# Will this change to a Trainium2 kernel pass its check?

The kernel runs 3 model parts in a row (tinyllama, hgrn, minicpm2) on the 8 cores of one Trainium2 chip. It is written with Tile and Bass and kept as a source tree under src/, which a build step joins into one file. The check builds it, runs it in the instruction-level simulator with the race detector on, and compares the outputs with a reference. The source before the change passes.

## The change

~~~diff
--- a/src/hgrn/ffn_out.py
+++ b/src/hgrn/ffn_out.py
@@ -12,6 +12,8 @@
     cx.hold(nc.vector, m, s.x1[i])
     s.y1[i] = cx.dve.tick(nc.vector.tensor_tensor(p.y1[i][:], bank.f[:, 0:OWN], p.x1[:, i, :], ALU.add))
     cx.arena.wide.give(bank, s.y1[i])
-def send_rows(cx, s, i):
+def send_y0(cx, s, i):
+    s.y0all[i] = cx.exchange.gather(f"y0r{i}", s.p.y0all[i][:], s.p.y0[i][:], s.y0[i])
+def send_y1(cx, s, i):
     s.y1all[i] = cx.exchange.gather(f"y1r{i}", s.p.y1all[i][:], s.p.y1[i][:], s.y1[i])
 
--- a/src/schedule.py
+++ b/src/schedule.py
@@ -22,6 +22,7 @@
         with cx.critical("decode_attention"):
             decode_attention(cx, h, m)
         store_prompt(cx, h)
+        tc.no_sync_barrier()
         with cx.critical("decode_feed_forward"):
             decode_feed_forward(cx, m)
         cx.nc.sync.dma_start(out=outs[2][:, :], in_=m.p.y2all[:].rearrange("p c n -> p (c n)"))
@@ -38,7 +39,7 @@
     t.x1all, t.y0T, h.mixed, h.x1all, h.parts, m.seen = {}, {}, {}, {}, {}, {}
     rotary = lambda: t_weights.rotary(cx, t.p)
     t.mixed = {}
-    order = [*tl[:6], rotary, *tl[6:-3], gate(t.x1all, 1), *tl[-3:], *hl, *ml[:2], gate(h.x1all, 2), *ml[2:]]
+    order = [*tl[:6], rotary, *tl[6:-3], gate(t.x1all, 1), *tl[-3:], *hl[:-1], gate(t.y0T, 0), hl[-1], *ml[:2], gate(h.x1all, 1), *ml[2:4], gate(m.seen, "x"), *ml[4:]]
     cx.stream = Stream(cx, order)
     t.p = t_plan.plan(cx)
     h.p = h_plan.plan(cx, t.p)
@@ -91,8 +92,7 @@
     m_weights.shape_rotary(cx, m.p)
     run(ins[2])
     run(outs[0], outs[1])
-    step(t.ends[0])
-    weave(outs[2], t.ends[0])
+    weave(outs[2], pause(2), t.ends[0])
     run(t.ends[1])
 def recurrence(cx, t, h):
     three = range(3)
@@ -113,12 +113,15 @@
 def recurrence_feed_forward(cx, h):
     ins = [h_in.ffn_in(cx, h, i) for i in range(3)]
     weave(ins[0], pause(4), h.x1s[2])
+    h_out.send_y0(cx, h, 0)
     run(h_out.ffn_out(cx, h, 0, 1, *cx.exchange.ends("s1")))
     run(ins[1])
+    h_out.send_y0(cx, h, 1)
     run(h_out.ffn_out(cx, h, 1, 0, *cx.exchange.ends("s2")))
     h_out.finish(cx, h, 0)
+    h_out.send_y0(cx, h, 2)
     run(ins[2])
-    h_out.send_rows(cx, h, 0)
+    h_out.send_y1(cx, h, 0)
     run(h_out.ffn_out(cx, h, 2, 1, *cx.exchange.ends("half0")))
     cx.stream.free("h_wd", cx.pe.now())
 def decode_attention(cx, h, m):
@@ -133,8 +136,8 @@
     m_project.clear_queries(cx, m)
     run(keys)
     m_warm.warm_up(cx, m, 6)
-    h_out.send_rows(cx, h, 1)
-    h_out.send_rows(cx, h, 2)
+    h_out.send_y1(cx, h, 1)
+    h_out.send_y1(cx, h, 2)
     m_project.project(cx, m)
     m_warm.warm_up(cx, m, 4)
     m_scores.scores(cx, m)
--- a/src/tinyllama/ffn_out.py
+++ b/src/tinyllama/ffn_out.py
@@ -26,5 +26,4 @@
     out = turn_out(cx, y, 256, p.y0m[i], s.vectors.col("h_g_a", 2), end, s.vectors.ready)
     stat = squares(cx, p.junk[:, 0:NEXT], y[:, 0:NEXT], p.y0m[i][:].bitcast(F32)[:, 128:129], end)
     s.y0T[i] = cx.exchange.gather(f"y0t{i}", s.next.y0T[i][:], p.y0m[i][:], out, stat)
-    s.y0all[i] = cx.exchange.gather(f"y0r{i}", s.next.y0all[i][:], y[:])
 
~~~

## Review

The diff reorders src/schedule.py, adds a barrier before decode_feed_forward and renames send_rows to send_y1 beside a new send_y0, which takes over the y0r gather from src/tinyllama/ffn_out.py. Reading the schedule around the hunks: how are gate, the stream order and the plans set up?

~~~text
$ cat -n src/schedule.py | sed -n '1,80p'
1	from types import SimpleNamespace
2	from src.common.consts import Consts
3	from src.common.context import Context
4	from src.common.order import pause, run, step, weave
5	from src.common.pipes import warm
6	from src.common.stream import Gate, Stream
7	from src.common.vectors import Vectors, own_rows
8	from src.hgrn import ffn_in as h_in, ffn_out as h_out, gates as h_gates, output as h_output, plan as h_plan, weights as h_weights
9	from src.minicpm2 import cache as m_cache, entry as m_entry, ffn as m_ffn, output as m_output, plan as m_plan, project as m_project, scores as m_scores, values as m_values, warm as m_warm, weights as m_weights
10	from src.tinyllama.config import NEXT, NEXT_D
11	from src.tinyllama import attend as t_attend, entry as t_entry, ffn_in as t_in, ffn_out as t_out, output as t_output, plan as t_plan, project as t_project, weights as t_weights
12	def build(tc, ins, outs):
13	    cx = Context(tc, ins, outs)
14	    with cx.stack:
15	        t, h, m = states(cx)
16	        with cx.critical("prompt"):
17	            prompt(cx, t, h, m)
18	        with cx.critical("recurrence"):
19	            recurrence(cx, t, h)
20	        with cx.critical("recurrence_feed_forward"):
21	            recurrence_feed_forward(cx, h)
22	        with cx.critical("decode_attention"):
23	            decode_attention(cx, h, m)
24	        store_prompt(cx, h)
25	        with cx.critical("decode_feed_forward"):
26	            decode_feed_forward(cx, m)
27	        cx.nc.sync.dma_start(out=outs[2][:, :], in_=m.p.y2all[:].rearrange("p c n -> p (c n)"))
28	def states(cx):
29	    t, h, m = SimpleNamespace(), SimpleNamespace(), SimpleNamespace()
30	    ti, hi, mi = cx.inputs("tinyllama"), cx.inputs("hgrn"), cx.inputs("minicpm2")
31	    cx.consts = Consts(cx)
32	    names, pieces = own_rows(h_weights.vectors(hi) + m_weights.vectors(mi))
33	    t.vectors = h.vectors = m.vectors = Vectors(cx, "late", names, pieces, cx.nc.gpsimd)
34	    t.own = Vectors(cx, "own_g", ["g", "g+"], t_weights.own_pieces(cx, ti), cx.nc.gpsimd)
35	    t.gains = Vectors(cx, "gains", range(16), t_weights.gain_pieces(ti), cx.nc.scalar, step=4)
36	    gate = lambda d, i: Gate(lambda: d.get(i))
37	    tl, hl, ml = t_weights.loads(cx, ti), h_weights.loads(hi), m_weights.loads(mi)
38	    t.x1all, t.y0T, h.mixed, h.x1all, h.parts, m.seen = {}, {}, {}, {}, {}, {}
39	    rotary = lambda: t_weights.rotary(cx, t.p)
40	    t.mixed = {}
41	    order = [*tl[:6], rotary, *tl[6:-3], gate(t.x1all, 1), *tl[-3:], *hl, *ml[:2], gate(h.x1all, 2), *ml[2:]]
42	    cx.stream = Stream(cx, order)
43	    t.p = t_plan.plan(cx)
44	    h.p = h_plan.plan(cx, t.p)
45	    m.p = m_plan.plan(cx, h.p)
46	    for s, names in ((t, "r hT projected turned v qkT p_read pT_read attended mixT x1 x1_turned hid parts down y0 y0all"), (h, "s x1 x1_turned hid y1 y1all")):
47	        for n in names.split():
48	            setattr(s, n, {})
49	    t.glu_done, t.next = None, h.p
50	    h.y0all, h.y0T, h.y0, h.trailed, h.done, h.gate_free = t.y0all, t.y0T, t.y0, [None, None], [None, None], [None, None]
51	    m.keys = {}
52	    return t, h, m
53	def prompt(cx, t, h, m):
54	    three = range(3)
55	    t.vectors.clear()
56	    cx.stream.advance()
57	    cx.consts.identity()
58	    t.gains.load()
59	    cx.consts.masks()
60	    cx.exchange.open()
61	    t.gains.turn()
62	    for i in three:
63	        t_entry.entry(cx, t, i)
64	    t_weights.shape_rotary(cx, t.p)
65	    t.own.load()
66	    t_weights.own_columns(cx, t.p)
67	    t.vectors.load(t.vectors.cleared)
68	    h_weights.bias(cx, h.p)
69	    m_weights.rotary(cx, m.p)
70	    projects, attends, outputs, x1s, ins, outs, t.ends = ([f(cx, t, i) for i in three] for f in (t_project.project, t_attend.attend, t_output.output, t_output.finish, t_in.ffn_in, t_out.ffn_out, t_out.finish))
71	    warm(cx, 8, t.p.hT[0][:, 0:4, :].rearrange("p k t -> p (k t)"), *t.hT[0])
72	    step(*projects[:2])
73	    run(projects[0])
74	    step(projects[2])
75	    run(projects[1])
76	    weave(attends[0], projects[2])
77	    step(attends[1], attends[1])
78	    run(outputs[0], attends[1])
79	    t.vectors.turn()
80	    t.own.turn()
~~~

Lines 41 and 50 show that the stream order carries the gates that the diff changes and that h.y0all and h.y0 alias t.y0all and t.y0, while weave and pause were not shown here. Following the hunks further down this file: where are send_y0's gather, its readers and m.seen placed in the later phases?

~~~text
$ cat -n src/schedule.py | sed -n '80,159p'
80	    t.own.turn()
81	    step(attends[2], attends[2])
82	    run(outputs[1])
83	    step(x1s[0])
84	    weave(attends[2], x1s[0])
85	    run(outputs[2])
86	    step(x1s[1])
87	    t_in.join_columns(cx, t)
88	    weave(ins[0], x1s[1], pause(5), x1s[2])
89	    run(ins[1])
90	    h_weights.forget_bias(cx, h)
91	    m_weights.shape_rotary(cx, m.p)
92	    run(ins[2])
93	    run(outs[0], outs[1])
94	    step(t.ends[0])
95	    weave(outs[2], t.ends[0])
96	    run(t.ends[1])
97	def recurrence(cx, t, h):
98	    three = range(3)
99	    h.glu_done, h.trail_free = t.glu_done, [t.down[2]]
100	    h_gates.join_columns(cx, h)
101	    gates, h.x1s = ([f(cx, h, i) for i in three] for f in (h_gates.gates, h_output.finish))
102	    part = cx.exchange.ends("part")
103	    run(gates[0])
104	    step(t.ends[2])
105	    weave(gates[1], t.ends[2])
106	    h.msg_free, h.flow_free = cx.exchange.ends("y0"), [t.y0[2]]
107	    run(h_output.output(cx, h, 0, 0, *part))
108	    run(gates[2])
109	    run(h_output.output(cx, h, 1, 1, *part))
110	    step(h.x1s[0])
111	    weave(h_output.output(cx, h, 2, 0, *cx.exchange.ends("s0")), h.x1s[0])
112	    run(h.x1s[1])
113	def recurrence_feed_forward(cx, h):
114	    ins = [h_in.ffn_in(cx, h, i) for i in range(3)]
115	    weave(ins[0], pause(4), h.x1s[2])
116	    run(h_out.ffn_out(cx, h, 0, 1, *cx.exchange.ends("s1")))
117	    run(ins[1])
118	    run(h_out.ffn_out(cx, h, 1, 0, *cx.exchange.ends("s2")))
119	    h_out.finish(cx, h, 0)
120	    run(ins[2])
121	    h_out.send_rows(cx, h, 0)
122	    run(h_out.ffn_out(cx, h, 2, 1, *cx.exchange.ends("half0")))
123	    cx.stream.free("h_wd", cx.pe.now())
124	def decode_attention(cx, h, m):
125	    keys = m_cache.turn_keys(cx, m)
126	    for _ in range(5):
127	        step(keys)
128	    h_out.finish(cx, h, 1)
129	    h_out.finish(cx, h, 2)
130	    m.y1, m.early_free, m.hidden_free = h.y1[2], [h.x1[2]], cx.pe.now()
131	    m_entry.entry(cx, m)
132	    m.seen["x"] = m.xall
133	    m_project.clear_queries(cx, m)
134	    run(keys)
135	    m_warm.warm_up(cx, m, 6)
136	    h_out.send_rows(cx, h, 1)
137	    h_out.send_rows(cx, h, 2)
138	    m_project.project(cx, m)
139	    m_warm.warm_up(cx, m, 4)
140	    m_scores.scores(cx, m)
141	    m_warm.warm_up(cx, m, 10)
142	    m_values.values(cx, m)
143	    m_warm.warm_up(cx, m, 16)
144	    arrived(cx, [*h.p.y0all, *h.p.y1all], [*h.y0all.values(), *h.y1all.values(), m.mixall])
145	def decode_feed_forward(cx, m):
146	    m_output.output(cx, m)
147	    m_warm.warm_up(cx, m, 14)
148	    m_ffn.ffn_in(cx, m)
149	    m_warm.warm_up(cx, m, 12)
150	    m_ffn.ffn_out(cx, m)
151	    cx.exchange.finish()
152	    arrived(cx, [m.p.y2all], [m.y2all])
153	def arrived(cx, tiles, marks):
154	    sp = cx.nc.sync
155	    cx.hold(sp, *marks)
156	    sp.clobber_nop([sp.lower_ap(t[:]) for t in tiles])
157	def store_prompt(cx, h):
158	    sp, (y0, y1, _) = cx.nc.sync, cx.outs
159	    for i in range(3):
~~~

The diff puts send_y0 into recurrence_feed_forward (lines 113-123 before the change), and lines 124-144 show line 144 waiting on h.y0all marks, and m.seen set at line 132; this file holds no gather itself. Following cx.exchange.gather and the y0 tiles of the diff across src: who writes, reads and waits on y0, y0m, y0all, and what defines gather and ends?

~~~text
$ grep -rnE 'y0|y1all|def gather|def ends|exchange\.|parts\b|seen|class Exchange|trail_free|flow_free|msg_free' src
src/minicpm2/output.py:18:    s.x1all = cx.exchange.gather("x13", p.xall[1][:], p.xm[1][:], end, stat)
src/minicpm2/values.py:34:    s.mixall = cx.exchange.gather("mix3", p.mixall[:], p.mix[:].rearrange("p g i c -> p (g i c)"), end)
src/minicpm2/plan.py:12:    p.hall = tile("parts", "hall3", [120, 8, 4 * N], at=0)
src/minicpm2/plan.py:13:    p.y2all = tile("parts", "y2all", [N, 8, OWN], at=1536)
src/minicpm2/ffn.py:28:    s.hall = cx.exchange.gather("hid3", p.hall[:], p.hT[:], end)
src/minicpm2/ffn.py:39:    s.y2all = cx.exchange.gather("y2", p.y2all[:], p.y2[:], end)
src/minicpm2/entry.py:24:    s.xall = cx.exchange.gather("x3", p.xall[0][:], p.xm[0][:], end, stat)
src/schedule.py:38:    t.x1all, t.y0T, h.mixed, h.x1all, h.parts, m.seen = {}, {}, {}, {}, {}, {}
src/schedule.py:46:    for s, names in ((t, "r hT projected turned v qkT p_read pT_read attended mixT x1 x1_turned hid parts down y0 y0all"), (h, "s x1 x1_turned hid y1 y1all")):
src/schedule.py:50:    h.y0all, h.y0T, h.y0, h.trailed, h.done, h.gate_free = t.y0all, t.y0T, t.y0, [None, None], [None, None], [None, None]
src/schedule.py:60:    cx.exchange.open()
src/schedule.py:99:    h.glu_done, h.trail_free = t.glu_done, [t.down[2]]
src/schedule.py:102:    part = cx.exchange.ends("part")
src/schedule.py:106:    h.msg_free, h.flow_free = cx.exchange.ends("y0"), [t.y0[2]]
src/schedule.py:111:    weave(h_output.output(cx, h, 2, 0, *cx.exchange.ends("s0")), h.x1s[0])
src/schedule.py:116:    run(h_out.ffn_out(cx, h, 0, 1, *cx.exchange.ends("s1")))
src/schedule.py:118:    run(h_out.ffn_out(cx, h, 1, 0, *cx.exchange.ends("s2")))
src/schedule.py:122:    run(h_out.ffn_out(cx, h, 2, 1, *cx.exchange.ends("half0")))
src/schedule.py:132:    m.seen["x"] = m.xall
src/schedule.py:144:    arrived(cx, [*h.p.y0all, *h.p.y1all], [*h.y0all.values(), *h.y1all.values(), m.mixall])
src/schedule.py:151:    cx.exchange.finish()
src/schedule.py:158:    sp, (y0, y1, _) = cx.nc.sync, cx.outs
src/schedule.py:161:        sp.dma_start(out=y0[rows, 0:NEXT_D].rearrange("t (c n) -> t c n", c=8), in_=h.p.y0all[i][:, :, 0:NEXT])
src/schedule.py:162:        sp.dma_start(out=y0[rows, NEXT_D:].rearrange("t (c n) -> t c n", c=8), in_=h.p.y0all[i][:, :, NEXT:])
src/schedule.py:163:        sp.dma_start(out=y1[rows, :], in_=h.p.y1all[i][:].rearrange("p c n -> p (c n)"))
src/common/norm.py:12:def gathered_root(cx, cols, every, slots, width, n, *after):
src/common/norm.py:15:    parts = every[0:n].rearrange("p c f -> p (c f)").bitcast(F32).rearrange("p (c f) -> p f c", f=pitch)[:, pitch - 1, 0:slots]
src/common/norm.py:17:    m = cx.dve.tick(nc.vector.tensor_reduce(cols[:, 0:1], parts, AX.X, ALU.add))
src/common/reduce.py:26:    return cx.exchange.scatter(name, every[:], stage[:].rearrange("p c n -> p (c n)"), *ends)
src/common/reduce.py:27:def add_parts(cx, every, rows, arrived):
src/common/arena.py:9:    "parts": 12288,
src/common/exchange.py:3:class Exchange:
src/common/exchange.py:7:    def gather(self, name, every, mine, *after):
src/common/exchange.py:23:    def ends(self, *kinds):
src/tinyllama/ffn_out.py:3:from src.common.reduce import add_parts, groups_of, send_partial
src/tinyllama/ffn_out.py:13:    s.parts[i] = yield from send_partial(cx, f"part{i}", p.stage[slot], p.parts[i], groups_of(NEXT, REST), hid, rows, *here, s.hid[i], s.attended[2], *cx.exchange.ends("mix"))
src/tinyllama/ffn_out.py:20:    bank, m = add_parts(cx, p.parts[i], slice(0, T), s.parts[i])
src/tinyllama/ffn_out.py:21:    y = p.y0[i]
src/tinyllama/ffn_out.py:23:    s.y0[i] = end = cx.dve.tick(nc.vector.tensor_tensor(y[:], bank.f[:, 0:256], p.x1[:, i, :], ALU.add))
src/tinyllama/ffn_out.py:26:    out = turn_out(cx, y, 256, p.y0m[i], s.vectors.col("h_g_a", 2), end, s.vectors.ready)
(72 lines in all)
~~~

The grep named src/common/exchange.py with gather at line 7 and ends at line 23, aliases of y0 at schedule line 50 and a writer at src/tinyllama/ffn_out.py line 23; it stopped at 40 of 72 lines. Read exchange.py: which semaphores, buffers, queues and name-matching kinds does a gather depend on, now that y0r is issued later?

~~~text
$ cat -n src/common/exchange.py | sed -n '1,80p'
1	from src.common.order import Mark
2	from src.common.types import F32, I32
3	class Exchange:
4	    ARRIVALS = 16
5	    def __init__(self, cx):
6	        self.cx, self.sent = cx, []
7	    def gather(self, name, every, mine, *after):
8	        return self._send(name, every, mine, after, repeat="R p f -> S p R f")
9	    def scatter(self, name, every, mine, *after):
10	        return self._send(name, every, mine, after, rearrange="R p (S f) -> S p R f")
11	    def _send(self, name, every, mine, after, **pattern):
12	        cx, pool = self.cx, self.cx.nc.gpsimd
13	        arrived, done = (cx.tc.alloc_semaphore(f"{name}_{end}") for end in ("in", "out"))
14	        cx.hold(pool, *after)
15	        pool.remote_dma_broadcast_einops(every.bitcast(I32), mine.bitcast(I32), remote_sem=arrived, local_sem=done, **pattern)
16	        end = Mark(done, pool.remote_dma_broadcast_local_sem_inc)
17	        self.sent.append((name, end))
18	        return Mark(arrived, self.ARRIVALS)
19	    def open(self):
20	        cx, t = self.cx, self.cx.consts.minus_half
21	        every = cx.arena.tile("const", "hello", [128, 8, 1], F32)
22	        self.opened = self.gather("hello", every[:], t[:], cx.consts.half_ready)
23	    def ends(self, *kinds):
24	        return [end for name, end in self.sent if name.startswith(kinds)]
25	    def finish(self):
26	        self.cx.hold(self.cx.nc.gpsimd, self.opened, *self.ends(""))
~~~

Exchange lines 23-24 list sends made so far, so ends("y0") at schedule line 106 no longer contains the y0r sends that the diff moves to later; msg_free may lose their end. Following t.next = h.p at schedule line 49 and its h_plan: where do y0, y0all and their neighbours lie?

~~~text
$ cat -n src/hgrn/plan.py | sed -n '1,60p'
1	from types import SimpleNamespace
2	from src.common.types import F32
3	def plan(cx, before):
4	    tile, three, arena = cx.arena.tile, range(3), cx.arena
5	    p = SimpleNamespace(junk=before.junk, glu=before.glu, row=before.row, y0=before.y0)
6	    p.b_f, p.b_o = tile("const", "b_f2", [128, 2], F32), tile("const", "b_o2", [128, 192])
7	    p.cols = tile("const", "cols2", [128, 16], F32)
8	    p.y0T = [tile("entry", f"y0T{i}", [128, 8, 258], at=4128 * i) for i in three]
9	    p.y0all = [tile("mix", f"y0all{i}", [128, 8, 256], at=4096 * i) for i in three]
10	    p.mixed = [tile("parts", f"mixed2_{i}", [128, 8, 192], at=4096 * i) for i in three]
11	    p.x1all = [tile("entry", f"x1all2_{i}", [128, 8, 258], at=4128 * i) for i in three]
12	    p.parts = [tile("parts", f"parts2_{i}", [128, 8, 192], at=4096 * i) for i in three]
13	    p.y1all = [tile("entry", f"y1all{i}", [128, 8, 192], at=3072 * i) for i in three]
14	    p.gate = tile("work", "gate_a", [128, 3, 128], F32, at=8192), tile("work", "gate_b", [64, 3, 128], F32, at=9728)
15	    p.soft = tile("work", "soft_a", [128, 3, 128], F32, at=11264), tile("work", "soft_b", [64, 3, 128], F32, at=12800)
16	    p.hid = [tile("work", f"hid2_{i}", [128, 512], at=at) for i, at in enumerate((6144, 7168, 14336))]
17	    p.stage = [tile("work", f"stage_h{i}", [128, 8, 192], at=3072 * i) for i in range(2)]
18	    arena.reuse("early", 13312)
19	    p.trail = [tile("early", f"trail{i}", [128, 2, 128], F32) for i in range(2)]
20	    p.sm = [tile("early", f"sm{i}", [128, 256]) for i in three]
21	    p.xb = [tile("early", f"xb2_{i}", [128, 192]) for i in range(2)]
22	    arena.reuse("early", 17920)
23	    p.x1m = [tile("early", f"x1m2_{i}", [128, 258]) for i in three]
24	    arena.reuse("flow")
25	    p.x1 = tile("flow", "x1_2", [128, 3, 192], F32)
26	    p.res = tile("flow", "res2", [128, 3, 192], F32)
27	    p.y1 = [tile("flow", f"y1_{i}", [128, 192]) for i in three]
28	    return p
~~~

The y0r source is y, which src/tinyllama/ffn_out.py line 21 takes from t.p.y0[i], allotted by t_plan at schedule line 43: at which bytes do t.p.y0 and its neighbours lie?

~~~text
$ cat -n src/tinyllama/plan.py | sed -n '1,60p'
1	from types import SimpleNamespace
2	from src.common.types import F32
3	def plan(cx):
4	    tile, three = cx.arena.tile, range(3)
5	    p = SimpleNamespace()
6	    p.cs = tile("const", "cs", [128, 3, 2, 32])
7	    p.cos, p.sin = tile("const", "cosf", [128, 3, 64], F32), tile("const", "sinf", [128, 3, 64], F32)
8	    p.cols = tile("const", "cols", [128, 32], F32)
9	    p.junk = tile("early", "junk", [128, 256], F32)
10	    p.hT = [tile("early", f"hT{i}", [128, 16, 128]) for i in three]
11	    p.qkT = tile("early", "qkT", [128, 3, 384])
12	    p.v = tile("early", "v", [128, 3, 64])
13	    p.first, p.second = (tile("early", n, [128, 5, 64], F32) for n in ("first", "second"))
14	    p.rot = [tile("early", f"rot{i}", [128, 6, 64]) for i in range(2)]
15	    cx.arena.reuse("early", 1024)
16	    p.glu = [tile("early", f"glu{i}", [128, 512], F32) for i in three]
17	    p.row = [tile("early", f"row{i}", [128, 128], F32) for i in three]
18	    cx.arena.reuse("early", 13312)
19	    p.hid = [tile("early", f"hid{i}", [128, 768]) for i in three]
20	    p.y0m = [tile("early", f"y0m{i}", [128, 258]) for i in three]
21	    p.mixT = [tile("flow", f"mixT{i}", [128, 256]) for i in three]
22	    p.x1 = tile("flow", "x1", [128, 3, 256], F32)
23	    p.x1m = [tile("flow", f"x1m{i}", [128, 258]) for i in three]
24	    p.y0 = [tile("flow", f"y0_{i}", [128, 256]) for i in three]
25	    p.xb = [tile("flow", f"xb{i}", [128, 256]) for i in range(2)]
26	    p.xown = tile("flow", "xown", [128, 3, 256])
27	    p.mixed = [tile("mix", f"mixed{i}", [128, 8, 256]) for i in three]
28	    p.x1all = [tile("entry", f"x1all{i}", [128, 8, 258]) for i in three]
29	    p.parts = [tile("parts", f"parts{i}", [128, 8, 256]) for i in three]
30	    p.wide_junk = tile("entry", "wide_junk", [128, 2048], at=0)
31	    p.stage = [tile("work", f"stage{i}", [128, 8, 256]) for i in range(2)]
32	    p.stage.append(tile("work", "stage2", [128, 8, 256], at=8192))
33	    p.p = [tile("work", f"p{h}", [128, 384]) for h in range(4)]
34	    p.pT = [tile("work", f"pT{h}", [128, 384]) for h in range(4)]
35	    return p
~~~

The two plans place y0 in "flow" behind mixT, x1 and x1m, while h places x1_2, res2 and y1 there from the reuse at line 24; y0all lies in "mix". Following gate and Stream from schedule lines 36-42: what does a Gate do to later loads, and which engine waits?

~~~text
$ cat -n src/common/stream.py | sed -n '1,80p'
1	from src.common.order import Mark
2	class Load:
3	    def __init__(self, name, shape, pieces):
4	        self.name, self.shape, self.pieces = name, shape, pieces
5	        self.after, self.freed, self.mark, self.tile = [], None, None, None
6	    def bytes(self):
7	        n = 2
8	        for x in self.shape[1:]:
9	            n *= x
10	        return -(-n // 32) * 32
11	class Pad:
12	    def __init__(self, size):
13	        self.size = size
14	class Gate:
15	    def __init__(self, mark):
16	        self.mark = mark
17	class Stream:
18	    SEMS = 14
19	    def __init__(self, cx, loads):
20	        self.cx, self.queue = cx, [x for x in loads if not isinstance(x, Pad)]
21	        self.loads = {x.name: x for x in loads if isinstance(x, Load)}
22	        self.sems = [cx.tc.alloc_semaphore(f"stream{k}") for k in range(self.SEMS)]
23	        self.counts, self.sent = [0] * self.SEMS, 0
24	        size = cx.arena.end["ring"] - cx.arena.start["ring"]
25	        head, live = 0, []
26	        for x in loads:
27	            if isinstance(x, Pad):
28	                head += x.size
29	            if not isinstance(x, Load):
30	                continue
31	            if head + x.bytes() > size:
32	                head = 0
33	            lo, hi = head, head + x.bytes()
34	            x.after = [y for a, b, y in live if a < hi and lo < b]
35	            left = [(a, min(b, lo), y) for a, b, y in live if a < lo] + [(max(a, hi), b, y) for a, b, y in live if b > hi]
36	            live = left + [(lo, hi, x)]
37	            x.tile = cx.arena.tile("ring", x.name, x.shape, at=lo)
38	            head = hi
39	    def advance(self):
40	        cx, nc = self.cx, self.cx.nc
41	        while self.queue and self._may_go(self.queue[0]):
42	            x = self.queue.pop(0)
43	            if isinstance(x, Gate):
44	                cx.hold(nc.sync, x.mark())
45	                continue
46	            if callable(x):
47	                x()
48	                continue
49	            if not x.pieces:
50	                x.mark = [m for y in x.after for m in y.freed]
51	                continue
52	            k = self.sent % self.SEMS
53	            self.sent += 1
54	            if self.counts[k]:
55	                cx.hold(nc.sync, Mark(self.sems[k], self.counts[k]))
56	            for y in x.after:
57	                cx.hold(nc.sync, *y.freed)
58	            for part, source in x.pieces:
59	                source = source(nc.sync) if callable(source) else source
60	                nc.sync.dma_start(out=part(x.tile), in_=source).then_inc(self.sems[k], 16)
61	                self.counts[k] += 16
62	            x.mark = Mark(self.sems[k], self.counts[k])
63	    def _may_go(self, x):
64	        return x.mark() is not None if isinstance(x, Gate) else callable(x) or all(y.freed is not None for y in x.after)
65	    def get(self, name):
66	        self.advance()
67	        x = self.loads[name]
68	        assert x.mark is not None, f"{name} has not been sent for"
69	        return x.tile, x.mark
70	    def free(self, name, *marks):
71	        self.loads[name].freed = marks
72	        self.advance()
~~~

As above, h.y1all and y0all live on into the decode phase by schedule line 144, and m.p is planned over h.p at line 45. In which areas, from which offset, does m_plan place its tiles, and does one meet y0 in flow or y0all in mix?

~~~text
$ cat -n src/minicpm2/plan.py | sed -n '1,60p'
1	from types import SimpleNamespace
2	from src.common.types import F32
3	from src.minicpm2.config import FF, GROUPS, N, OWN, PAIRS, ROWS
4	def plan(cx, before):
5	    tile, arena = cx.arena.tile, cx.arena
6	    p = SimpleNamespace(junk=before.junk, y1=before.y1)
7	    p.cs = tile("const", "cs3", [N, 2, 32])
8	    p.cos, p.sin = tile("const", "cosf3", [N, 64], F32), tile("const", "sinf3", [N, 64], F32)
9	    p.cols = tile("const", "cols3", [ROWS, 16], F32)
10	    p.xall = [tile("entry", f"xall3_{i}", [128, 8, 50], at=9216 + 800 * i) for i in range(2)]
11	    p.mixall = tile("entry", "mixall3", [64, 8, ROWS], at=10816)
12	    p.hall = tile("parts", "hall3", [120, 8, 4 * N], at=0)
13	    p.y2all = tile("parts", "y2all", [N, 8, OWN], at=1536)
14	    arena.reuse("early", 13312)
15	    p.xm = [tile("early", f"xm3_{i}", [128, 50]) for i in range(2)]
16	    p.res = tile("early", "res3", [N, OWN], F32)
17	    p.x1 = tile("early", "x1_3", [N, OWN], F32)
18	    p.xb = tile("early", "xb3", [N, OWN])
19	    p.mix = tile("early", "mix3", [64, GROUPS, PAIRS, 2])
20	    p.hT = tile("early", "hT3", [120, 4 * N])
21	    p.y2 = tile("early", "y2", [N, OWN])
22	    arena.reuse("work", 6144)
23	    p.first, p.second = (tile("work", n, [N, GROUPS + 1, 64], F32) for n in ("first3", "second3"))
24	    p.rot = tile("work", "rot3", [N, GROUPS + 1, 2, 64])
25	    p.v = tile("work", "v3new", [N, 64])
26	    p.k = tile("work", "k3new", [128, PAIRS])
27	    p.q = tile("work", "q3", [128, PAIRS * 78])
28	    p.p = tile("work", "prob3", [ROWS, 641])
29	    p.new = tile("work", "new3", [ROWS, N])
30	    p.pT = tile("work", "pT3", [128, 6, ROWS])
31	    p.silu = tile("work", "silu3", [N, FF], F32)
32	    p.hid = tile("work", "hid3", [N, FF])
33	    return p
~~~

Stream lines 43-48 put the gate's wait on nc.sync and lines 65-68 assert that a load was sent by its first get; m_plan names no tile in flow or mix. The earlier list was cut before hgrn. Following p.y0 at hgrn plan line 5 and the moved gathers: who in hgrn writes or reads y0, y0all, msg_free, flow_free and x1all?

~~~text
$ grep -rnE 'y0|y1all|msg_free|flow_free|trail_free|x1all|stream\.(get|free)|\.seen|def ' src/hgrn
src/hgrn/ffn_out.py:4:def ffn_out(cx, s, i, slot, *free):
src/hgrn/ffn_out.py:6:    w, here = cx.stream.get("h_wd")
src/hgrn/ffn_out.py:9:def finish(cx, s, i):
src/hgrn/ffn_out.py:15:def send_rows(cx, s, i):
src/hgrn/ffn_out.py:16:    s.y1all[i] = cx.exchange.gather(f"y1r{i}", s.p.y1all[i][:], s.p.y1[i][:], s.y1[i])
src/hgrn/gates.py:6:def join_columns(cx, s):
src/hgrn/gates.py:7:    w, here = cx.stream.get("yuf")
src/hgrn/gates.py:8:    half, room = cx.stream.get("yu_half")
src/hgrn/gates.py:12:def gates(cx, s, i):
src/hgrn/gates.py:14:    w, here = cx.stream.get("yuf")
src/hgrn/gates.py:15:    half, _ = cx.stream.get("yu_half")
src/hgrn/gates.py:16:    x, arrived = p.y0T[i], s.y0T[i]
src/hgrn/gates.py:37:        cx.stream.free("yuf", marks[4])
src/hgrn/gates.py:38:        cx.stream.free("yu_half", marks[4])
src/hgrn/gates.py:43:def _recur(cx, s, i, h, y, uf, line, mark):
src/hgrn/gates.py:64:    cx.hold(nc.vector, feed, s.trailed[h], *(s.trail_free if i == 0 else ()))
src/hgrn/config.py:5:def operand(every):
src/hgrn/output.py:6:def output(cx, s, i, slot, *free):
src/hgrn/output.py:8:    w, here = cx.stream.get("wo2")
src/hgrn/output.py:12:        cx.stream.free("wo2", cx.pe.now())
src/hgrn/output.py:13:def finish(cx, s, i):
src/hgrn/output.py:15:    cx.hold_pool(s.y0[i], p.b_o_in, *s.flow_free)
src/hgrn/output.py:16:    res = cx.pool.tick(nc.gpsimd.tensor_tensor(p.res[:, i, :], p.y0[i][:, 0:OWN], p.b_o[:], ALU.add))
src/hgrn/output.py:19:            cx.hold_pool(*s.msg_free)
src/hgrn/output.py:28:    cx.hold(nc.scalar, *s.msg_free)
src/hgrn/output.py:32:    s.x1all[i] = cx.exchange.gather(f"x1_2{i}", p.x1all[i][:], p.x1m[i][:], end, stat, s.x1m_clear)
src/hgrn/plan.py:3:def plan(cx, before):
src/hgrn/plan.py:5:    p = SimpleNamespace(junk=before.junk, glu=before.glu, row=before.row, y0=before.y0)
src/hgrn/plan.py:8:    p.y0T = [tile("entry", f"y0T{i}", [128, 8, 258], at=4128 * i) for i in three]
src/hgrn/plan.py:9:    p.y0all = [tile("mix", f"y0all{i}", [128, 8, 256], at=4096 * i) for i in three]
src/hgrn/plan.py:11:    p.x1all = [tile("entry", f"x1all2_{i}", [128, 8, 258], at=4128 * i) for i in three]
src/hgrn/plan.py:13:    p.y1all = [tile("entry", f"y1all{i}", [128, 8, 192], at=3072 * i) for i in three]
src/hgrn/weights.py:6:def loads(ins):
src/hgrn/weights.py:16:def vectors(ins):
src/hgrn/weights.py:18:def bias(cx, p):
src/hgrn/weights.py:22:def forget_bias(cx, s):
src/hgrn/ffn_in.py:6:def ffn_in(cx, s, i):
src/hgrn/ffn_in.py:8:    w, here = cx.stream.get("h_wgu")
src/hgrn/ffn_in.py:9:    x, arrived = p.x1all[i], s.x1all[i]
src/hgrn/ffn_in.py:24:        cx.stream.free("h_wgu", m)
~~~

As above, ml[4:] now waits for m.seen x set at schedule line 132, after turn_keys is stepped at lines 125-127, and stream line 68 refuses a get that comes too soon. Following m_weights.loads: in which order stand the loads of src/minicpm2, and which file and line fetches each?

~~~text
$ grep -rnE 'Load\(|Pad\(|return \[|stream\.(get|free)|loads|\.get\(|\.free\(' src/minicpm2
src/minicpm2/warm.py:4:    w, here = cx.stream.get("wqkv3")
src/minicpm2/output.py:7:    w, here = cx.stream.get("wo3")
src/minicpm2/output.py:11:    cx.stream.free("wo3", m)
src/minicpm2/values.py:6:    v, here = cx.stream.get("v3")
src/minicpm2/values.py:28:    cx.stream.free("v3", m)
src/minicpm2/project.py:8:    return [every[:, k, 0:N] for k in range(8)] + [every[:, 2 * k, N : 2 * N] for k in range(4)]
src/minicpm2/project.py:11:    w, here = cx.stream.get("wqkv3")
src/minicpm2/weights.py:6:def loads(ins):
src/minicpm2/weights.py:11:    return [
src/minicpm2/weights.py:12:        Load("k3", [128, N, BLOCKS * E], cache("k_past")),
src/minicpm2/weights.py:13:        Load("wqkv3", [128, 12, QKV], qkv),
src/minicpm2/weights.py:14:        Load("v3", [128, N, BLOCKS * E], cache("v_past")),
src/minicpm2/weights.py:15:        Load("wo3", [64, 8 * GROUPS, OWN], plain(ins["w_o"], p=64)),
src/minicpm2/weights.py:16:        Load("wgu3", [128, 12, 2 * FF], paired(ins["w_gate"], 0, FF, OWN) + paired(ins["w_up"], FF, FF, OWN)),
src/minicpm2/weights.py:17:        Load("wd3", [FF_ROWS, 32, OWN], [(lambda t: t[:].rearrange("p (c j) n -> p c (j n)", j=FF_BLOCKS), ins["w_down"].rearrange("(c p j) n -> p c (j n)", p=FF_ROWS, j=FF_BLOCKS))]),
src/minicpm2/weights.py:20:    return [("m_" + n, ins[n]) for n in ("g_a", "g_m")]
src/minicpm2/ffn.py:10:    w, here = cx.stream.get("wgu3")
src/minicpm2/ffn.py:19:    cx.stream.free("wgu3", m)
src/minicpm2/ffn.py:31:    w, here = cx.stream.get("wd3")
src/minicpm2/ffn.py:34:    cx.stream.free("wd3", m)
src/minicpm2/ffn.py:35:    cx.stream.free("wqkv3", m)
src/minicpm2/cache.py:8:    k, here = cx.stream.get("k3")
src/minicpm2/scores.py:8:    k, _ = cx.stream.get("k3")
src/minicpm2/scores.py:25:    cx.stream.free("k3", m)
~~~

The lists show k3, wqkv3, v3 and wo3 before the new m.seen gate, wgu3 and wd3 behind it, and y0 read by the pool in hgrn/output.py line 16; msg_free precedes scalar and pool work there. Open are the barrier and weave. Following tc.no_sync_barrier in the diff: what does the library do at it?

~~~text
$ grep -rnE no_sync_barrier lib/concourse
(library or docs, not printed)
~~~

The grep pointed to lib/concourse/tile_rust.pyi lines 823-824: the method exists and does nothing inside a critical body, and line 823 begins in mid-sentence. Read the whole comment there: does the barrier remove or add waits, or only fix the order, and on which engines?

~~~text
$ cat -n lib/concourse/tile_rust.pyi | sed -n '790,840p'
(library or docs, not printed)
~~~

The comment in tile_rust.pyi lines 821-823 showed that, outside a critical body, the barrier holds work traced earlier in its basic block ahead of later work on each engine and adds no waits, and that a later strict barrier lifts this for loops, branches and block() bodies behind that one; it was not shown to remove any waits. The weave helper and the contents of hl were not read and stay open, weighed as small. Does the changed kernel match the reference with no race or stall?

## Verdict

1. The change sends y0r later, makes ends("y0") at schedule line 106 shorter, changes one stream gate, adds two, drops one step before a weave and adds a barrier.
2. Lost wait: msg_free no longer holds y0r. It precedes work at hgrn/output.py lines 19 and 28. y0t reads y0m and is still in the list. y0r reads p.y0.
3. Bytes before p.y0, at four bytes an element for F32 tiles and two for the others (4128 = 8*258*2): mixT 1536, x1 3072, x1m 1548, so y0 starts at 6156 or later. In hgrn flow, x1_2 2304, res2 2304 and y1 1152 end at 5760, if reuse restarts at zero (likely). The minicpm2 plan places no tile in flow or mix, so y0 and y0all likely survive.
4. hgrn/output.py line 16 reads y0. Line 144 still waits for the y0all arrivals before store_prompt, and exchange.finish still waits for the y0r ends.
5. Gates: stream lines 43-45 put waits on sync. k3, wqkv3, v3 and wo3 stand before the m.seen gate. wgu3 and wd3 follow it, and get advances the queue after line 132 has set m.seen.
6. The barrier stands outside the critical bodies and adds no waits; store_prompt already stands after arrived.
7. Open: weave with pause(2), and the name of hl[-1], were not read; a stall there is unlikely. The result is likely a pass.

Forecast: passes.

## The check

~~~text
tile_stack_tinyllama_hgrn_minicpm2.py: 45 modules, 1477 lines
Relative error of output 0 in the simulator: 4.346e-03
Relative error of output 1 in the simulator: 6.054e-03
Relative error of output 2 in the simulator: 5.971e-03
1 passed
~~~

## What the pass rests on

The changed kernel passed, with relative errors up to 6.054e-03. The y0r arrivals come later now, so the sync wait of arrived on h.y0all before the stores is the candidate. Following cx.hold from that function: how does hold turn marks into waits, and can it skip one?

~~~text
$ grep -rnE 'def hold|def hold_pool|wait_ge|wait_op|def critical|def covered|seen|tile_critical|release|acquire' src/common
src/common/order.py:21:                engine.wait_ge(m.sem, m.value)
src/common/context.py:22:    def critical(self, name):
src/common/context.py:26:        with self.tc.tile_critical(name=name, done=done):
src/common/context.py:30:    def hold_pool(self, *marks):
~~~

The grep showed a wait_ge at src/common/order.py line 21 and critical and hold_pool in src/common/context.py, and no line on skipping. Read order.py around that line: is a wait dropped when the engine has passed a higher one, and how do weave and pause, left open before, run their generators?

~~~text
$ cat -n src/common/order.py | sed -n '1,60p'
1	from collections import namedtuple
2	Mark = namedtuple("Mark", "sem value section", defaults=(None,))
3	class Progress:
4	    def __init__(self, cx, name):
5	        self.cx, self.sem, self.count = cx, cx.tc.alloc_semaphore(name), 0
6	    def tick(self, inst):
7	        inst.then_inc(self.sem, 1)
8	        self.count += 1
9	        return self.now()
10	    def now(self):
11	        return Mark(self.sem, self.count, self.cx.section) if self.count else None
12	class Holds:
13	    def __init__(self, cx):
14	        self.cx, self.passed = cx, {}
15	    def __call__(self, engine, *marks):
16	        for m in marks:
17	            if m is None or m.section not in (None, self.cx.section):
18	                continue
19	            key = engine.engine, m.sem.name, m.section
20	            if self.passed.get(key, 0) < m.value:
21	                engine.wait_ge(m.sem, m.value)
22	                self.passed[key] = m.value
23	def run(*stages):
24	    for s in stages:
25	        for _ in s:
26	            pass
27	def step(*stages):
28	    for s in stages:
29	        next(s, None)
30	def pause(gaps):
31	    for _ in range(gaps):
32	        yield
33	def weave(main, *others):
34	    left = list(others)
35	    for _ in main:
36	        while left:
37	            if next(left[0], left) is left:
38	                left.pop(0)
39	                continue
40	            break
41	    run(*left)
~~~

As above, line 144 and the stores after it are the place to break, and context.py line 26 passes done to tile_critical. Read context.py: what is done, and could the end of a critical section itself bring the y0all arrivals to the sync engine before store_prompt?

~~~text
$ cat -n src/common/context.py | sed -n '1,60p'
1	from contextlib import ExitStack, contextmanager
2	from src.common.arena import Arena
3	from src.common.exchange import Exchange
4	from src.common.order import Holds, Progress
5	class Context:
6	    def __init__(self, tc, ins, outs):
7	        self.tc, self.nc, self.ins, self.outs = tc, tc.nc, ins, outs
8	        self.stack = ExitStack()
9	        self.arena = Arena(tc.nc, self.stack)
10	        self.section, self.hold = None, Holds(self)
11	        self.pe, self.act, self.dve, self.pool = self.counters = [Progress(self, n) for n in ("pe", "act", "dve", "pool")]
12	        self.exchange = Exchange(self)
13	        self.pids = {}
14	        self.stream = self.consts = self.squared = None
15	    def pid(self, engine):
16	        if engine.engine not in self.pids:
17	            self.pids[engine.engine] = engine.partition_id()
18	        return self.pids[engine.engine]
19	    def progress(self):
20	        return [c.now() for c in self.counters]
21	    @contextmanager
22	    def critical(self, name):
23	        self.section, self.arena.touched, done = name, {}, {}
24	        for c in self.counters:
25	            c.count = 0
26	        with self.tc.tile_critical(name=name, done=done):
27	            yield
28	            for m in filter(None, self.progress()):
29	                done[m.sem, m.value] = [x.tensor[:] for x in self.arena.touched.values()]
30	    def hold_pool(self, *marks):
31	        self.hold(self.nc.gpsimd, self.pool.now(), *marks)
32	    def inputs(self, layer):
33	        return {k[len(layer) + 1 :]: v for k, v in self.ins.items() if k.startswith(layer + "_")}
~~~

Holds skips a wait for a mark of another section, but arrival marks carry no section, and nothing in these two files hands y0all arrivals to sync; weave runs leftovers to the end at order.py line 41. Following remote_dma_broadcast_einops from exchange.py: does one arrival prove earlier sends landed?

~~~text
$ grep -rnE '(remote|send|arriv|DMA|queue|ring).*(in order|order|overtake|FIFO|fifo|race)' docs
(library or docs, not printed)
~~~

Two lines of docs/trainium-docs/engines/05-dma-engines.md bear on this: by line 425, inside a single queue of a single SDMA engine, the completion of a later descriptor does not prove that an earlier one is done writing; line 510, marked there as an inference without measurement, has the reader of another core's data await the whole increment of the DMA that sent it. Does taking h.y0all out of the arrived wait of decode_attention leave the stores of y0all unordered with the y0r writes?

The arrival wait of sync on h.y0all at the end of decode_attention orders the later y0r writes before store_prompt reads h.p.y0all. The change sends y0r after line 106 has taken ends("y0"), so msg_free no longer carries their ends. The waits left there are on y1all and mixall, which other sends raise. Without the y0all marks, the DMAs of store_prompt and the remote writes of y0r meet in the same bytes with nothing between them, which the race detector should report as a data race.

~~~diff
--- a/src/schedule.py
+++ b/src/schedule.py
@@ -144,7 +144,7 @@
     m_warm.warm_up(cx, m, 10)
     m_values.values(cx, m)
     m_warm.warm_up(cx, m, 16)
-    arrived(cx, [*h.p.y0all, *h.p.y1all], [*h.y0all.values(), *h.y1all.values(), m.mixall])
+    arrived(cx, [*h.p.y0all, *h.p.y1all], [*h.y1all.values(), m.mixall])
 def decode_feed_forward(cx, m):
     m_output.output(cx, m)
     m_warm.warm_up(cx, m, 14)
~~~

The kernel should build, and the race detector should stop the run with a RaceCondition between a y0r remote write of a y0all tile and the sync DMA of store_prompt that reads it.

~~~text
tile_stack_tinyllama_hgrn_minicpm2.py: 45 modules, 1477 lines
E   concourse.bass_interp.WorkerRaceCondition: Worker process crashed during simulation: 1 (exit code 1), 2 (exit code 1), 5 (exit code 1), 6 (exit code 1), 7 (exit code 1), 8 (exit code 1)
E   Worker 1 raised bass_rust.RaceCondition: Multi-core race on timed_kernel/y0all0_196: prior op issued by core 0, current op issued by core 0 (detected on core 0)
E   READ(timed_kernel/y0all0_196) without proper synchronization with prior op WRITE(timed_kernel/y0all0_196) that updates y0r0_in to 2, but this READ only waited on y0r0_in >= 0. The current op is SDMA packets on HWDGE queue of SP (qSPDynamicHW) engines 0,1,2,3,4,5,6,7,8,9,10,11,12,13,14,15 (#84 on engine 0).
E   Prior Instruction I-2678 :  PL RemoteDMABroadcastHostgenTriggerAnt out=[dt.int32@timed_kernel/y0all0_196_set:[[1024, 128], [1, 1024]]] in=[dt.int32@timed_kernel/y0_0_163_set:[[128, 128], [1, 128]]] contiguous_bytes=512 remote_sem=167 remote_sem_name=y0r0_in local_sem_update=SyncUpdate(sync_type='semaphore', id=168, ant_name='y0r0_out', update_mode='sem-add-imm', update_value=16, update_reg=None) src_stride_d=0 src_stride_i=262144 src_stride_j=0 dst_stride_s=512 dst_stride_i=262144 dst_stride_j=0 dim_i=128 dim_j=1 dst_shared=False cce=0 cce_dtype=0 replica_group_size=8 port_peer_only=False  layer=timed_kernel
E   Current Instruction I-3548 :  SP DMACopy wait:S[pe]>=238 out=[dt.bfloat16@out_0_set:[[2048, 128], [192, 8], [1, 192]]] in=[dt.bfloat16@timed_kernel/y0all0_196_set:[[2048, 128], [256, 8], [1, 192]]] queue=qSPDynamicHW mode=Copy oob_is_err=True cce_op=AluOpType.bypass single_packet=False ant_dge_precooked=True  update:S[DMAHW0_88]+=16 layer=timed_kernel
E   Prior WRITE AP: PhysicalAccessPattern(ap=[[1024, 128], [1, 128]], offset=0, dtype=dt.int32, dynamic_ap_info=None, memref='timed_kernel/y0all0_196', memsetref='timed_kernel/y0all0_196_set', shape_register=None, bass_ap=None)
E   Current READ AP: PhysicalAccessPattern(ap=[[2048, 128], [256, 8], [1, 192]], offset=0, dtype=dt.bfloat16, dynamic_ap_info=None, memref='timed_kernel/y0all0_196', memsetref='timed_kernel/y0all0_196_set', shape_register=None, bass_ap=None)
E   Shadow view of prior WRITE:391
E   Shadow view of current READ:2056
E   Prior Instruction Traceback:
E     File "test_sim_stack_tinyllama_hgrn_minicpm2.py", line 1161, in test_tile_stack_tinyllama_hgrn_minicpm2
E       _rtest()
E     File "test_sim_stack_tinyllama_hgrn_minicpm2.py", line 867, in test_tile_stack_tinyllama_hgrn_minicpm2
E       _ret = tile_stack_tinyllama_hgrn_minicpm2_kernel(tc, ins, outs)
E     File "src/main.py:6, in tile_stack_tinyllama_hgrn_minicpm2_kernel
E       schedule__build(tc, ins, outs)
E     File "src/schedule.py:21, in schedule__build
E       schedule__recurrence_feed_forward(cx, h)
E     File "src/schedule.py:116, in schedule__recurrence_feed_forward
E       hgrn_ffn_out__send_y0(cx, h, 0)
E     File "src/hgrn/ffn_out.py:16, in hgrn_ffn_out__send_y0
E       s.y0all[i] = cx.exchange.gather(f"y0r{i}", s.p.y0all[i][:], s.p.y0[i][:], s.y0[i])
E     File "src/common/exchange.py:8, in gather
E       return self._send(name, every, mine, after, repeat="R p f -> S p R f")
E     File "src/common/exchange.py:15, in _send
E       pool.remote_dma_broadcast_einops(every.bitcast(common_types__I32), mine.bitcast(common_types__I32), remote_sem=arrived, local_sem=done, **pattern)
E     File "concourse/bass.py", line 830, in remote_dma_broadcast_einops
E   Current Instruction Traceback:
E     File "test_sim_stack_tinyllama_hgrn_minicpm2.py", line 1161, in test_tile_stack_tinyllama_hgrn_minicpm2
E       _rtest()
E     File "test_sim_stack_tinyllama_hgrn_minicpm2.py", line 867, in test_tile_stack_tinyllama_hgrn_minicpm2
E       _ret = tile_stack_tinyllama_hgrn_minicpm2_kernel(tc, ins, outs)
E     File "src/main.py:6, in tile_stack_tinyllama_hgrn_minicpm2_kernel
E       schedule__build(tc, ins, outs)
E     File "src/schedule.py:24, in schedule__build
E       schedule__store_prompt(cx, h)
E     File "src/schedule.py:164, in schedule__store_prompt
E       sp.dma_start(out=y0[rows, 0:tinyllama_config__NEXT_D].rearrange("t (c n) -> t c n", c=8), in_=h.p.y0all[i][:, :, 0:tinyllama_config__NEXT])
E   caused by RuntimeError: in instruction I-3548: OpDebugInfo(OpDebugInfoData { op_name: None, tensorizer_id: None, filename: Some("tile_stack_tinyllama_hgrn_minicpm2.py"), lineno: Some(1454), bass_funcname: Some("schedule__store_prompt"), kernel_name: Some("test_tile_stack_tinyllama_hgrn_minicpm2:timed_kernel"), 
E   (The other workers' errors are in this exception's `raised`, and on stderr.)
1 failed
~~~

## Why

In the changed kernel, send_y0 in src/hgrn/ffn_out.py gathers p.y0 into the y0all tiles during recurrence_feed_forward, and each send raises an arrival semaphore of its own, such as y0r0_in. The unchanged arrived call that ends decode_attention in src/schedule.py makes nc.sync wait on the h.y0all marks before store_prompt reads those tiles. With only those marks removed, worker 1 raised RaceCondition: a sync DMA read y0all0 with y0r0_in waited for only to >= 0, against the y0r0 write that updates it to 2. The runs do not isolate the later sending, the stream gates, the barrier, the pause(2) weave or the shorter msg_free list. In these runs, store_prompt held when nc.sync had first waited on the y0all arrivals, and raced when it had waited on the y1all and mixall marks without them.

Read before the verdict: src/schedule.py:1-80, src/schedule.py:80-159, src/common/exchange.py:1-80, src/hgrn/plan.py:1-60, src/tinyllama/plan.py:1-60, src/common/stream.py:1-80, src/minicpm2/plan.py:1-60, lib/concourse/tile_rust.pyi:790-840.
